# Will this change to a Trainium2 kernel pass its check?

The kernel runs 4 model parts in a row (aimv2, gmlpb, mamba370, rnnt) on the 8 cores of one Trainium2 chip. It is written with Tile and Bass and kept as a source tree under src/, which a build step joins into one file. The check builds it, runs it in the instruction-level simulator with the race detector on, and compares the outputs with a reference. The source before the change passes.

## The change

~~~diff
--- a/src/aimv2/attention.py
+++ b/src/aimv2/attention.py
@@ -43,8 +43,8 @@
         self.env.nc.tensor.transpose(out=self.back, in_=self.o[:], identity=self.env.consts.ident[:])
     def emit(self):
         self.env.nc.scalar.copy(out=self.out, in_=self.back.rearrange("p (c n) -> p c n", c=self.out.shape[1]))
-def pipelined(env, qkv, mix, tiles):
-    blocks = [Block(env, qkv, mix, i, 3 * (n % 2), (6, 7)) for n, i in enumerate(tiles)]
+def pipelined(env, qkv, jobs):
+    blocks = [Block(env, qkv, mix, i, 3 * (n % 2), (6, 7)) for n, (mix, i) in enumerate(jobs)]
     for b in blocks[:2]:
         b.scores()
         b.top_of_row()
@@ -64,8 +64,10 @@
         if n:
             blocks[n - 1].emit()
         b.divide()
+        yield n
     b.turn_back(b.ps[1])
     b.emit()
+    yield n + 1
 def in_background(env, qkv, mix, tiles):
     for i in tiles:
         b = Block(env, qkv, mix, i, 4, (7, 7))
--- a/src/aimv2/mlp.py
+++ b/src/aimv2/mlp.py
@@ -1,6 +1,6 @@
 from src.aimv2.config import DK, GROUP, HT, LOADS
 from src.common.env import ACT, ALU
-from src.common.tables import EXP_TANH, use
+from src.common.tables import EXP_TANH, LOG_EXP, use
 N = 96
 def silu_times(env, out, tmp, gate, up):
     nc = env.nc
@@ -35,7 +35,9 @@
                     w, m = self.w[m0 + i]
                     for k in range(DK):
                         nc.tensor.matmul(ps[:, j, i, :], w[:, j, k, 128 * m : 128 * m + 128], h2[:, k, :], start=k == 0, stop=k == DK - 1)
+            env.background("c", 1)
             silu_times(env, self.hid[:, m0 : m0 + GROUP, :], env.tile("act_ab")[:], ps[:, 0], ps[:, 1])
+        use(env, LOG_EXP)
         for _ in self.project(0, 3):
             pass
         return self.y0T
--- a/src/aimv2/mlp_tp.py
+++ b/src/aimv2/mlp_tp.py
@@ -30,7 +30,7 @@
                         yield
             silu_times(env, hid[:n, m, :], env.tile("act_c")[:n], *(p[:n].rearrange("p r c -> p (r c)") for p in ps))
             yield
-        banks, part = env.banks([5, 6]), env.tile("part_c")
+        banks, part = env.banks([4, 5]), env.tile("part_c")
         for d in range(DK):
             ps = banks.tile([128, CORES, C])
             for m, (_, n) in enumerate(TP_TILES):
--- a/src/aimv2/norm_in.py
+++ b/src/aimv2/norm_in.py
@@ -39,24 +39,23 @@
         for j, ps in enumerate(self.ps):
             at = 128 * (2 * pair + j)
             self.env.nc.vector.tensor_copy(out=self.qkv.hT[:, :, at : at + 128], in_=ps[:])
-    def run(self):
+    def run(self, before_last):
         env, qkv, pairs = self.env, self.qkv, TILES // 2
         use(env, LOG_EXP)
-        warm(env, 14)
+        warm(env, 11)
         for n in range(pairs):
             self.squares(n)
-            qkv.store()
             if n:
                 self.store(n - 1)
             self.scale(n)
             self.turn()
-            if n == 1:
+            if n == 0:
                 qkv.fold()
-            if n < 2:
-                warm(env, 5)
+            if n < 3:
+                warm(env, (6, 11, 4)[n])
             qkv.after_pair(n - 1)
+        before_last()
         self.store(pairs - 1)
-        qkv.store()
         qkv.after_pair(pairs - 1)
         qkv.store()
 def own_x(env, part):
--- a/src/aimv2/oproj.py
+++ b/src/aimv2/oproj.py
@@ -1,22 +1,26 @@
 from src.aimv2.config import D, DK, HEADS, PARTS
-from src.common.env import ALU
-from src.common.norms import rms_scale
+from src.common.env import ACT, ALU
+from src.common.norms import rsqrt
 def oproj(env, part, w_o, got, xT, vec, banks, rms_bank):
     nc, n = env.nc, PARTS[part][0]
     x2, xg, sq, rs, h2 = (env.tile(f"{k}_{part}") for k in ("x2", "xg", "sq", "rs", "h2"))
-    first = None
-    for bank, d0 in zip(banks, (0, DK // 2)):
-        ps = env.bank(bank, [128, DK // 2, n])
-        for d in range(DK // 2):
-            at = 128 * (d0 + d)
+    total, half, first = env.bank(rms_bank, [128, n]), DK // 2, None
+    for j in range(2):
+        ps, cut = env.bank(banks[j], [128, half, n]), slice(half * j, half * j + half)
+        for d in range(half):
+            at = 128 * (half * j + d)
             for k in range(HEADS):
                 nc.tensor.matmul(ps[:, d, :], w_o[:, k, at : at + 128], got[:, k, :], start=k == 0, stop=k == HEADS - 1)
-        cut = slice(d0, d0 + DK // 2)
         ins = nc.vector.tensor_tensor(out=x2[:, cut], in0=ps[:], in1=xT[:, cut], op=ALU.add)
         first = first or ins
+        nc.scalar.activation(out=sq[:, cut], in_=x2[:, cut], func=ACT.Square)
+        for d in range(half * j, half * j + half):
+            nc.vector.tensor_scalar(out=xg[:, d, :], in0=x2[:, d, :], scalar1=vec.col("g_m", d), scalar2=None, op0=ALU.mult)
     for d in range(DK):
-        nc.vector.tensor_scalar(out=xg[:, d, :], in0=x2[:, d, :], scalar1=vec.col("g_m", d), scalar2=None, op0=ALU.mult)
-    rms_scale(env, env.bank(rms_bank, [128, n])[:], sq[:], rs[:], x2[:], DK, D)
-    nc.vector.tensor_tensor(out=h2[:], in0=xg[:], in1=rs[:].unsqueeze(1).to_broadcast([128, DK, n]), op=ALU.mult)
+        nc.tensor.matmul(total[:], env.consts.ones[:], sq[:, d, :], start=d == 0, stop=d == DK - 1)
+    rsqrt(env, rs[:], total[:], 1.0 / D)
+    for j in range(2):
+        cut = slice(half * j, half * j + half)
+        nc.vector.tensor_tensor(out=h2[:, cut], in0=xg[:, cut], in1=rs[:].unsqueeze(1).to_broadcast([128, half, n]), op=ALU.mult)
     return x2, h2, first
 
--- a/src/aimv2/plan.py
+++ b/src/aimv2/plan.py
@@ -9,37 +9,37 @@
         "g_a16": Buf([128, DK], BF16, "start", "a_norm"),
         "g_a": Buf([128, DK], F32, "start", "a_norm"),
         "x_rs": Buf([128, 2], F32, "start", "a_norm", 4),
-        "hT": Buf([128, DK, T], BF16, "a_norm", "a_oproj"),
-        "w_qkv": Buf([128, 3, DK, E], BF16, "start", "a_oproj"),
-        "qT": Buf([128, T], BF16, "a_qkv", "m_in"),
-        "kT": Buf([128, T], BF16, "a_qkv", "m_in"),
-        "v": Buf([128, TILES, E], BF16, "a_qkv", "m_in"),
-        "att_p": Buf([128, T], BF16, "a_att", "m_in", 2),
-        "att_pt": Buf([128, TILES, 128], BF16, "a_att", "m_in", 2),
-        "att_s": Buf([128, 4], F32, "a_att", "m_in", 4),
-        "att_o": Buf([128, E], BF16, "a_att", "m_in", 2),
-        "w_o": Buf([128, HEADS, 1024], BF16, "a_norm", "m_in"),
+        "hT": Buf([128, DK, T], BF16, "a_norm", "a_att"),
+        "w_qkv": Buf([128, 3, DK, E], BF16, "start", "a_att"),
+        "qT": Buf([128, T], BF16, "a_qkv", "g_in"),
+        "kT": Buf([128, T], BF16, "a_qkv", "g_in"),
+        "v": Buf([128, TILES, E], BF16, "a_qkv", "g_in"),
+        "att_p": Buf([128, T], BF16, "a_att", "g_in", 2),
+        "att_pt": Buf([128, TILES, 128], BF16, "a_att", "g_in", 2),
+        "att_s": Buf([128, 4], F32, "a_att", "g_in", 4),
+        "att_o": Buf([128, E], BF16, "a_att", "g_in", 2),
+        "w_o": Buf([128, HEADS, 1024], BF16, "a_norm", "g_spat"),
         "w_dn0": Buf([128, HT, 512], BF16, "a_qkv", "a_mlp"),
         "w_dn1": Buf([128, HT, 512], BF16, "m_out", "end"),
         "hid_ab": Buf([128, HT, 96], BF16, "a_mlp", "end"),
         "act_ab": Buf([128, 2, 96], F32, "a_mlp", "a_mlp", 3),
-        "w_guC": Buf([128, 2, DK, 352], BF16, "m_mix", "r_mlp"),
-        "w_dnC": Buf([128, 3, 1024], BF16, "m_mix", "end"),
-        "h2_c_all": Buf([128, DK, 512], BF16, "m_mix", "r_mlp"),
-        "act_c": Buf([128, 512], F32, "r_rec", "end", 2),
-        "hid_c": Buf([128, 3, 512], BF16, "r_in", "end"),
+        "w_guC": Buf([128, 2, DK, 352], BF16, "g_out", "r_mlp"),
+        "w_dnC": Buf([128, 3, 1024], BF16, "g_out", "end"),
+        "h2_c_all": Buf([128, DK, 512], BF16, "g_out", "r_mlp"),
+        "act_c": Buf([128, 512], F32, "m_in", "end", 2),
+        "hid_c": Buf([128, 3, 512], BF16, "m_in", "end"),
         "part_c": Buf([128, 8, DK, 64], BF16, "r_mlp", "end"),
         "sums_c": Buf([128, 8, DK, 64], BF16, "r_mlp", "end"),
     }
     for i, (_, n) in enumerate(LOADS):
         b[f"w_gu{i}"] = Buf([128, 2, DK, 128 * n], BF16, "a_norm", "a_mlp")
-    for part, att, o, up, end in (("ab", "a_att", "a_oproj", "a_mlp", "end"), ("c", "a_oproj", "m_in", "m_mix", "end")):
+    for part, att, o, up, end in (("ab", "a_att", "a_oproj", "a_mlp", "end"), ("c", "a_att", "g_in", "m_in", "end")):
         n = PARTS[part][0]
         b |= {
             f"x_own_{part}": Buf([n, 1024], BF16, "a_norm", "a_att"),
-            f"xT_{part}": Buf([128, DK, n], BF16, "a_att", up),
+            f"xT_{part}": Buf([128, DK, n], BF16, "a_norm" if part == "ab" else "a_att", up),
             f"mix_{part}": Buf([128, HEADS, n], BF16, att, up),
-            f"got_{part}": Buf([128, HEADS, n], BF16, o, up),
+            f"got_{part}": Buf([128, HEADS, n], BF16, "start" if part == "ab" else o, up),
             f"x2_{part}": Buf([128, DK, n], F32, o, end),
             f"xg_{part}": Buf([128, DK, n], BF16, o, up),
             f"sq_{part}": Buf([128, DK, n], BF16, o, up),
@@ -49,5 +49,5 @@
         }
         for half in range(2):
             b[f"y0_{part}{half}"] = Buf([n, 512], BF16, "g_in" if part == "ab" else "r_in", "end")
-    return b | vectors.bufs("aimv2", 8, "start", "a_att", "m_in")
+    return b | vectors.bufs("aimv2", 8, "start", "a_att", "g_in")
 
--- a/src/aimv2/qkv.py
+++ b/src/aimv2/qkv.py
@@ -12,9 +12,9 @@
         self.gain16, self.gain = self.env.tile("g_a16"), self.env.tile("g_a")
         self.env.stream.load(self.gain16[:], self.env.ins["aimv2_g_a"].rearrange("(p k) -> p k", k=DK))
     def fold(self):
-        self.env.nc.vector.tensor_copy(out=self.gain[:], in_=self.gain16[:])
+        self.env.nc.gpsimd.tensor_copy(out=self.gain[:], in_=self.gain16[:])
         for k in range(DK):
-            self.env.nc.vector.tensor_scalar(out=self.w[:, :, k, :], in0=self.w[:, :, k, :], scalar1=self.gain[:, k : k + 1], scalar2=None, op0=ALU.mult)
+            self.env.nc.gpsimd.tensor_scalar(out=self.w[:, :, k, :], in0=self.w[:, :, k, :], scalar1=self.gain[:, k : k + 1], scalar2=None, op0=ALU.mult)
     def project(self, j, t0, n):
         nc, ps, dst = self.env.nc, self.banks.tile([128, 512]), (self.qT, self.kT)[j]
         for k in range(DK):
@@ -43,9 +43,8 @@
         self.banks = self.env.banks([6, 7])
         for tiles in (range(4), range(4, 8), range(8, 10)):
             self.value(tiles)
-        self.project(0, 512, 256)
+        self.project(0, 512, 512)
         self.store()
-    def query_c(self):
-        self.project(0, 768, 512)
+        self.project(0, 1024, 256)
         self.store()
 
--- a/src/aimv2/stages.py
+++ b/src/aimv2/stages.py
@@ -21,28 +21,27 @@
         for key, tiles in (("k", (2, 3)), ("q", (4, 5)), ("v", (6, 7, 8, 9))):
             qkv.load(key)
             norm.load(tiles)
-        self.vec.load()
         env.load_pid()
         own = {"ab": own_x(env, "ab")}
+        self.vec.load()
         self.mlp.load_up(0, 1)
-        self.w_o, self.mix = env.tile("w_o"), env.tile("mix_ab")
+        self.w_o, self.got, self.mix = env.tile("w_o"), env.tile("got_ab"), {p: env.tile(f"mix_{p}") for p in PARTS}
         env.stream.load(self.w_o[:], env.ins["aimv2_w_o"].rearrange("(k p) d -> p k d", p=128))
         own["c"] = own_x(env, "c")
-        self.mlp.load_up(1, 3)
-        norm.run()
-        pipelined(env, qkv, self.mix, PARTS["ab"][1])
-        self.vec.turn(7)
-        self.xT = {"ab": own_xT(env, "ab", own["ab"], 6), "c": own_xT(env, "c", own["c"], 7)}
+        self.mlp.load_up(1, 5)
+        self.xT = {}
+        norm.run(lambda: self.xT.update(ab=own_xT(env, "ab", own["ab"], 6)))
+        for n in pipelined(env, qkv, [(self.mix["ab"], i) for i in range(6)] + [(self.mix["c"], i) for i in (6, 7)]):
+            if n == 6:
+                exchange(env, [(self.got[:], self.mix["ab"][:])], rearrange="R p S k -> S p R k")
+        self.xT["c"] = own_xT(env, "c", own["c"], 3)
+        self.vec.turn(4)
     def cross(self):
-        env, got = self.env, self.env.tile("got_ab")
-        exchange(env, [(got[:], self.mix[:])], rearrange="R p S k -> S p R k")
-        self.qkv.query_c()
-        mix_c = env.tile("mix_c")
-        env.background.add("c", in_background(env, self.qkv, mix_c, PARTS["c"][1]))
-        env.background.add("c", self.rest_of_c(mix_c))
-        env.background("c", 3)
-        self.x2, self.h2, first = oproj(env, "ab", self.w_o, got, self.xT["ab"], self.vec, [0, 1], 2)
+        env = self.env
+        self.x2, self.h2, first = oproj(env, "ab", self.w_o, self.got, self.xT["ab"], self.vec, [0, 1], 2)
         env.stream.hold(first)
+        env.background.add("c", in_background(env, self.qkv, self.mix["c"], (8, 9)))
+        env.background.add("c", self.rest_of_c())
     def feed_forward(self):
         env = self.env
         env.y0T = self.mlp.run(self.h2, self.x2)
@@ -56,9 +55,9 @@
         yield from self.mlp.project(1, 7)
         send(env, "ab", rows(env, "ab", env.y0T, 1, 7), 1, "bg")
         yield
-    def rest_of_c(self, mix):
+    def rest_of_c(self):
         env, got = self.env, self.env.tile("got_c")
-        exchange(env, [(got[:], mix[:])], "bg", rearrange="R p S k -> S p R k")
+        exchange(env, [(got[:], self.mix["c"][:])], "bg", rearrange="R p S k -> S p R k")
         yield
         x2, h2, _ = oproj(env, "c", self.w_o, got, self.xT["c"], self.vec, [4, 5], 6)
         yield
--- a/src/mamba370/conv.py
+++ b/src/mamba370/conv.py
@@ -2,7 +2,7 @@
 from src.common.tables import SILU, use
 from src.mamba370.config import T, TAPS
 def conv(env, prm, u, c):
-    nc, ps = env.nc, env.bank(4 + c % 2, [128, T])
+    nc, ps = env.nc, env.bank(6 + c % 2, [128, T])
     use(env, SILU)
     for j in range(TAPS):
         nc.tensor.matmul(ps[:], prm.diag[:, c, j, :], u[:, c, j : j + T], start=j == 0, stop=j == TAPS - 1)
--- a/src/mamba370/plan.py
+++ b/src/mamba370/plan.py
@@ -13,7 +13,7 @@
         "m_heads": Buf([128, 3, MYH], F32, "g_in", "m_mix"),
         "m_small": Buf([128, 3, MYH], BF16, "g_in", "m_in"),
         "m_skip": Buf([128, 2, 128], BF16, "g_in", "m_mix"),
-        "m_w_o": Buf([128, INNER // 128, OUT], BF16, "g_in", "r_rec"),
+        "m_w_o": Buf([128, INNER // 128, OUT], BF16, "g_spat", "r_rec"),
         "m_junk": Buf([64, 512], BF16, "m_in", "m_in"),
         "m_rs": Buf([64, 1], F32, "m_in", "m_in"),
         "m_h_rows": Buf([64, 512], BF16, "m_in", "m_in"),
--- a/src/rnnt/plan.py
+++ b/src/rnnt/plan.py
@@ -3,15 +3,15 @@
 from src.rnnt.config import D, DK, HID, HT, SEQS, STEPS, T
 def bufs():
     b = vectors.bufs("rnnt", 32, "g_in", "r_in", "end")
-    for key, k, n, born, dies in (("w_in", DK, 1536, "g_in", "r_in"), ("w_back", DK, 1536, "g_in", "r_rec"), ("w_o", DK, D, "m_out", "end"), ("w_mup", DK, HID, "m_out", "end"), ("w_mdown", HT, D, "m_out", "end")):
+    for key, k, n, born, dies in (("w_in", DK, 1536, "g_out", "r_in"), ("w_back", DK, 1536, "g_out", "r_rec"), ("w_o", DK, D, "m_out", "end"), ("w_mup", DK, HID, "m_out", "end"), ("w_mdown", HT, D, "m_out", "end")):
         b[f"r_{key}"] = Buf([128, k, n], BF16, born, dies)
     for key in ("state", "r", "z", "n", "d"):
         b[f"r_{key}"] = Buf([128, DK, SEQS], F32, "r_rec", "r_rec", 2)
     for gate in "rz":
         b[f"r_drive_{gate}"] = Buf([128, 2, STEPS, DK, SEQS], BF16, "r_in", "r_rec")
     return b | {
-        "r_h0": Buf([SEQS, D], BF16, "g_in", "r_in"),
-        "r_b_in": Buf([1, 1536], BF16, "g_in", "r_in"),
+        "r_h0": Buf([SEQS, D], BF16, "g_out", "r_in"),
+        "r_b_in": Buf([1, 1536], BF16, "g_out", "r_in"),
         "r_h0T": Buf([128, DK, SEQS], BF16, "r_in", "r_rec"),
         "r_trail": Buf([128, DK, STEPS, SEQS], BF16, "r_rec", "end"),
         "r_x": Buf([128, DK, T], F32, "r_mlp", "end"),
--- a/src/schedule.py
+++ b/src/schedule.py
@@ -5,6 +5,7 @@
 from src.common.background import Background
 from src.common.env import Env
 from src.common.stream import Stream
+from src.common.warm import warm
 from src.gmlpb import plan as gmlpb_plan
 from src.gmlpb.stages import Gmlpb
 from src.mamba370 import plan as mamba_plan
@@ -24,36 +25,37 @@
             aimv2, gmlpb, mamba, rnnt = Aimv2(env), Gmlpb(env), Mamba(env), Rnnt(env)
             aimv2.attend()
             aimv2.cross()
-            aimv2.mlp.load_up(3, 6)
+            aimv2.mlp.load_up(5, 6)
             gmlpb.prm.load()
             gmlpb.prm.load_pos()
             aimv2.mlp.load_down(0)
             aimv2.feed_forward()
             mamba.prm.load()
             gmlpb.prm.load_out()
-            rnnt.prm.load()
             gmlpb.enter(aimv2.first_rows)
-            bg("c", 5)
+            bg("c", 1)
+            warm(env, 10, 0)
             gmlpb.project()
             bg.add("m", mamba.prm.prepare())
-            bg("c", 5)
             bg("m", 4)
+            bg("c", 1)
             gmlpb.spatial()
-            mamba.prm.load_out(0, 6)
+            mamba.prm.load_out(0, 8)
             bg.finish("m")
-            bg("c", 5)
             gmlpb.finish()
+            rnnt.prm.load()
             mamba.enter()
-            bg("c", 4)
+            bg("c", 1)
+            warm(env, 10, 0)
             mamba.scan()
-            mamba.prm.load_out(6, 16)
+            mamba.prm.load_out(8, 16)
             for _ in mamba.prm.prepare_out():
                 pass
-            bg("c", 1)
+            bg("c", 12)
             mamba.finish()
             rnnt.prm.fetch("w_o", "w_mup", "w_mdown")
             aimv2.mlp.load_down(1)
-            bg("c", 1)
+            bg("c", 3)
             bg.add("y2", mamba.rest())
             rnnt.recur()
             rnnt.finish()
~~~

## Review

The change moves buffer lifetimes, banks, background steps and the attention exchange. How does src/common/arena.py place buffers, and what does it do when two lifetimes overlap or the space runs out?

~~~text
$ cat -n src/common/arena.py | sed -n '1,48p'
1	from dataclasses import dataclass
2	from math import prod
3	from concourse import mybir
4	BF16, F32 = mybir.dt.bfloat16, mybir.dt.float32
5	LIMIT, BANK = 206 * 1024, 2048
6	@dataclass
7	class Buf:
8	    shape: list
9	    dtype: object
10	    born: str
11	    dies: str
12	    slots: int = 1
13	    @property
14	    def bytes(self):
15	        size = prod(self.shape[1:]) * (2 if self.dtype == BF16 else 4)
16	        return (size + 31) // 32 * 32 * self.slots
17	def place(bufs, stages):
18	    at, done = {}, []
19	    for name, b in sorted(bufs.items(), key=lambda kv: (-kv[1].bytes, kv[0])):
20	        lo, hi = stages.index(b.born), stages.index(b.dies)
21	        assert lo <= hi, name
22	        off = 0
23	        for o, size, l, h in sorted(done):
24	            if l <= hi and lo <= h and o < off + b.bytes and off < o + size:
25	                off = o + size
26	        at[name] = off
27	        done.append((off, b.bytes, lo, hi))
28	    top = max(o + s for o, s, _, _ in done)
29	    assert top <= LIMIT, f"SBUF plan needs {top} of {LIMIT} bytes"
30	    return at
31	class Arena:
32	    def __init__(self, env, stages, bufs):
33	        self.bufs, self.at, self.count = bufs, place(bufs, stages), {}
34	        self.sbuf, self.psum = env.pool("arena"), env.psum_pool("banks")
35	    def tile(self, name, shape=None):
36	        b, n = self.bufs[name], self.count.get(name, 0)
37	        self.count[name] = n + 1
38	        off = self.at[name] + b.bytes // b.slots * (n % b.slots)
39	        return self.sbuf.tile(list(shape or b.shape), b.dtype, offset=off, name=f"{name}_{n}")
40	    def bank(self, i, shape, dtype=F32):
41	        n = self.count[i] = self.count.get(i, 0) + 1
42	        return self.psum.tile(list(shape), dtype, offset=BANK * i, name=f"bank{i}_{n}")
43	class Banks:
44	    def __init__(self, arena, banks):
45	        self.arena, self.banks, self.n = arena, list(banks), 0
46	    def tile(self, shape, dtype=F32):
47	        self.n += 1
48	        return self.arena.bank(self.banks[(self.n - 1) % len(self.banks)], shape, dtype)
~~~

How does src/schedule.py order the stages and name the phases?

~~~text
$ cat -n src/schedule.py | sed -n '1,62p'
1	from concourse import mybir
2	from src.aimv2 import plan as aimv2_plan
3	from src.aimv2.stages import Aimv2
4	from src.common import consts, vectors
5	from src.common.background import Background
6	from src.common.env import Env
7	from src.common.stream import Stream
8	from src.gmlpb import plan as gmlpb_plan
9	from src.gmlpb.stages import Gmlpb
10	from src.mamba370 import plan as mamba_plan
11	from src.mamba370.stages import Mamba
12	from src.rnnt import plan as rnnt_plan
13	from src.rnnt.stages import Rnnt
14	E = mybir.EngineType
15	STAGES = "start a_norm a_qkv a_att a_oproj a_mlp g_in g_spat g_out m_in m_mix m_out r_in r_rec r_mlp end".split()
16	def run(tc, ins, outs):
17	    bufs = consts.BUFS | aimv2_plan.bufs() | gmlpb_plan.bufs() | mamba_plan.bufs() | rnnt_plan.bufs()
18	    with Env(tc, ins, outs, STAGES, bufs) as env:
19	        env.stream, env.background = Stream(env), Background()
20	        bg = env.background
21	        with tc.manual_schedule(engines={E.PE, E.Activation, E.DVE, E.SP}):
22	            vectors.clear_rows(env, ("aimv2", "gmlpb", "mamba", "rnnt"))
23	            env.consts = consts.Consts(env)
24	            aimv2, gmlpb, mamba, rnnt = Aimv2(env), Gmlpb(env), Mamba(env), Rnnt(env)
25	            aimv2.attend()
26	            aimv2.cross()
27	            aimv2.mlp.load_up(3, 6)
28	            gmlpb.prm.load()
29	            gmlpb.prm.load_pos()
30	            aimv2.mlp.load_down(0)
31	            aimv2.feed_forward()
32	            mamba.prm.load()
33	            gmlpb.prm.load_out()
34	            rnnt.prm.load()
35	            gmlpb.enter(aimv2.first_rows)
36	            bg("c", 5)
37	            gmlpb.project()
38	            bg.add("m", mamba.prm.prepare())
39	            bg("c", 5)
40	            bg("m", 4)
41	            gmlpb.spatial()
42	            mamba.prm.load_out(0, 6)
43	            bg.finish("m")
44	            bg("c", 5)
45	            gmlpb.finish()
46	            mamba.enter()
47	            bg("c", 4)
48	            mamba.scan()
49	            mamba.prm.load_out(6, 16)
50	            for _ in mamba.prm.prepare_out():
51	                pass
52	            bg("c", 1)
53	            mamba.finish()
54	            rnnt.prm.fetch("w_o", "w_mup", "w_mdown")
55	            aimv2.mlp.load_down(1)
56	            bg("c", 1)
57	            bg.add("y2", mamba.rest())
58	            rnnt.recur()
59	            rnnt.finish()
60	            gmlpb.emit()
61	            for name in ("rest", "c"):
62	                bg.finish(name)
~~~

Arena places by stage lifetime and asserts a 206 * 1024 byte limit; schedule.py lists 16 stages and runs PE, Activation, DVE and SP under manual_schedule. How does src/aimv2/stages.py order attention, exchange and the background part before the change?

~~~text
$ cat -n src/aimv2/stages.py | sed -n '1,70p'
1	from src.aimv2.attention import in_background, pipelined
2	from src.aimv2.config import PARTS
3	from src.aimv2.emit import rows, send
4	from src.aimv2.mlp import Mlp
5	from src.aimv2.mlp_tp import MlpTp
6	from src.aimv2.norm_in import NormIn, own_x, own_xT
7	from src.aimv2.oproj import oproj
8	from src.aimv2.qkv import Qkv
9	from src.common.exchange import exchange
10	from src.common.vectors import Vectors
11	class Aimv2:
12	    def __init__(self, env):
13	        self.env, ins = env, env.ins
14	        self.vec = Vectors(env, "aimv2", [("g_m", ins["aimv2_g_m"], 128)])
15	        self.qkv, self.mlp = Qkv(env), Mlp(env)
16	    def attend(self):
17	        env, qkv = self.env, self.qkv
18	        norm = NormIn(env, qkv)
19	        norm.load([0, 1])
20	        qkv.load_gain()
21	        for key, tiles in (("k", (2, 3)), ("q", (4, 5)), ("v", (6, 7, 8, 9))):
22	            qkv.load(key)
23	            norm.load(tiles)
24	        self.vec.load()
25	        env.load_pid()
26	        own = {"ab": own_x(env, "ab")}
27	        self.mlp.load_up(0, 1)
28	        self.w_o, self.mix = env.tile("w_o"), env.tile("mix_ab")
29	        env.stream.load(self.w_o[:], env.ins["aimv2_w_o"].rearrange("(k p) d -> p k d", p=128))
30	        own["c"] = own_x(env, "c")
31	        self.mlp.load_up(1, 3)
32	        norm.run()
33	        pipelined(env, qkv, self.mix, PARTS["ab"][1])
34	        self.vec.turn(7)
35	        self.xT = {"ab": own_xT(env, "ab", own["ab"], 6), "c": own_xT(env, "c", own["c"], 7)}
36	    def cross(self):
37	        env, got = self.env, self.env.tile("got_ab")
38	        exchange(env, [(got[:], self.mix[:])], rearrange="R p S k -> S p R k")
39	        self.qkv.query_c()
40	        mix_c = env.tile("mix_c")
41	        env.background.add("c", in_background(env, self.qkv, mix_c, PARTS["c"][1]))
42	        env.background.add("c", self.rest_of_c(mix_c))
43	        env.background("c", 3)
44	        self.x2, self.h2, first = oproj(env, "ab", self.w_o, got, self.xT["ab"], self.vec, [0, 1], 2)
45	        env.stream.hold(first)
46	    def feed_forward(self):
47	        env = self.env
48	        env.y0T = self.mlp.run(self.h2, self.x2)
49	    def first_rows(self):
50	        self.env.y0_rows = rows(self.env, "ab", self.env.y0T, 0, 3)
51	        self.env.background.add("rest", self.rest())
52	    def rest(self):
53	        env = self.env
54	        send(env, "ab", env.y0_rows, 0, "bg")
55	        yield
56	        yield from self.mlp.project(1, 7)
57	        send(env, "ab", rows(env, "ab", env.y0T, 1, 7), 1, "bg")
58	        yield
59	    def rest_of_c(self, mix):
60	        env, got = self.env, self.env.tile("got_c")
61	        exchange(env, [(got[:], mix[:])], "bg", rearrange="R p S k -> S p R k")
62	        yield
63	        x2, h2, _ = oproj(env, "c", self.w_o, got, self.xT["c"], self.vec, [4, 5], 6)
64	        yield
65	        self.tp = MlpTp(env)
66	        self.tp.load()
67	        yield from self.tp.run(x2, h2)
68	        for half in range(2):
69	            send(env, "c", rows(env, "c", self.tp.y0T, half, 5), half, "bg")
70	            yield
~~~

Those lines show the exchange of mix_ab after attention, query_c, then the background part, with mix_c created late; the change creates mix_c before norm.run and adds tiles 6 and 7 to the pipeline. Open hazards: placement, banks, exchange order, background counts. How does in_background end, and how many steps does one block take?

~~~text
$ cat -n src/aimv2/attention.py | sed -n '69,85p'
69	def in_background(env, qkv, mix, tiles):
70	    for i in tiles:
71	        b = Block(env, qkv, mix, i, 4, (7, 7))
72	        b.scores()
73	        b.top_of_row()
74	        yield
75	        b.exp()
76	        yield
77	        b.turn()
78	        yield
79	        b.values()
80	        b.inverse()
81	        b.divide()
82	        yield
83	        b.turn_back(b.ps[1])
84	        b.emit()
85	        yield
~~~

Each background block yields five times. How does src/common/background.py count a step?

~~~text
$ grep -rnE . src/common/background.py
1:class Background:
2:    def __init__(self):
3:        self.chains = {}
4:    def add(self, name, gen):
5:        self.chains.setdefault(name, []).append(gen)
6:    def __call__(self, name, n=1):
7:        chain = self.chains.get(name, [])
8:        while n and chain:
9:            try:
10:                next(chain[0])
11:                n -= 1
12:            except StopIteration:
13:                chain.pop(0)
14:    def finish(self, name):
15:        self(name, 10**6)
~~~

A step skips finished generators. Which banks and how many steps does the tensor parallel MLP of part c take in src/aimv2/mlp_tp.py?

~~~text
$ cat -n src/aimv2/mlp_tp.py | sed -n '1,47p'
1	from concourse import bass
2	from src.aimv2.config import DK, TP, TP_TILES
3	from src.aimv2.mlp import silu_times
4	from src.common.env import ALU
5	from src.common.exchange import exchange
6	from src.common.tokens import C, CORES
7	class MlpTp:
8	    def __init__(self, env):
9	        self.env = env
10	    def load(self):
11	        env, ins = self.env, self.env.ins
12	        self.w, self.w_dn = env.tile("w_guC"), env.tile("w_dnC")
13	        for j, key in enumerate(("gate", "up")):
14	            env.stream.load(self.w[:, j], ins[f"aimv2_w_{key}"][:, bass.ds(env.pid * TP, TP)].rearrange("(k p) h -> p k h", p=128))
15	        for m, (h0, n) in enumerate(TP_TILES):
16	            env.stream.load(self.w_dn[:n, m, :], ins["aimv2_w_down"][bass.ds(env.pid * TP + h0, n), :])
17	    def run(self, x2, h2):
18	        env, nc = self.env, self.env.nc
19	        h_all = env.tile("h2_c_all")
20	        flat = h_all[:].rearrange("p a b -> p (a b)").rearrange("p (r k n) -> p r k n", r=CORES, k=DK)
21	        exchange(env, [(flat, h2[:])], "bg", repeat="R p k n -> S p R k n")
22	        yield
23	        hid = env.tile("hid_c")
24	        for m, (h0, n) in enumerate(TP_TILES):
25	            ps = [env.bank(b, [128, CORES, C]) for b in (4, 5)]
26	            for j in range(2):
27	                for k in range(DK):
28	                    nc.tensor.matmul(ps[j][:n], self.w[:, j, k, h0 : h0 + n], flat[:, :, k, :], start=k == 0, stop=k == DK - 1)
29	                    if k % 4 == 3:
30	                        yield
31	            silu_times(env, hid[:n, m, :], env.tile("act_c")[:n], *(p[:n].rearrange("p r c -> p (r c)") for p in ps))
32	            yield
33	        banks, part = env.banks([5, 6]), env.tile("part_c")
34	        for d in range(DK):
35	            ps = banks.tile([128, CORES, C])
36	            for m, (_, n) in enumerate(TP_TILES):
37	                nc.tensor.matmul(ps[:], self.w_dn[:n, m, 128 * d : 128 * d + 128], hid[:n, m, :], start=m == 0, stop=m == 2)
38	            nc.scalar.copy(out=part[:, :, d, :], in_=ps[:])
39	            yield
40	        sums, self.y0T = env.tile("sums_c"), env.tile("y0T_c")
41	        exchange(env, [(sums[:], part[:])], "bg", rearrange="R p S d n -> S p R d n")
42	        yield
43	        ps = env.bank(4, [128, DK, C])
44	        for r in range(CORES):
45	            nc.tensor.matmul(ps[:], env.consts.ident[:], sums[:, r], start=r == 0, stop=r == CORES - 1)
46	        nc.vector.tensor_tensor(out=self.y0T[:], in0=ps[:], in1=x2[:], op=ALU.add)
47	        yield
~~~

Where else is background stepped?

~~~text
$ grep -rnE 'background|bg\(' src
src/aimv2/stages.py:1:from src.aimv2.attention import in_background, pipelined
src/aimv2/stages.py:41:        env.background.add("c", in_background(env, self.qkv, mix_c, PARTS["c"][1]))
src/aimv2/stages.py:42:        env.background.add("c", self.rest_of_c(mix_c))
src/aimv2/stages.py:43:        env.background("c", 3)
src/aimv2/stages.py:51:        self.env.background.add("rest", self.rest())
src/aimv2/attention.py:69:def in_background(env, qkv, mix, tiles):
src/schedule.py:5:from src.common.background import Background
src/schedule.py:19:        env.stream, env.background = Stream(env), Background()
src/schedule.py:20:        bg = env.background
src/schedule.py:36:            bg("c", 5)
src/schedule.py:39:            bg("c", 5)
src/schedule.py:40:            bg("m", 4)
src/schedule.py:44:            bg("c", 5)
src/schedule.py:47:            bg("c", 4)
src/schedule.py:52:            bg("c", 1)
src/schedule.py:56:            bg("c", 1)
src/gmlpb/stages.py:13:        env, bg = self.env, self.env.background
src/gmlpb/stages.py:18:            bg("prep", 1)
src/gmlpb/stages.py:23:        env, prm, bg = self.env, self.prm, self.env.background
src/rnnt/recur.py:5:    nc, trail, bg = env.nc, env.tile("r_trail"), env.background
src/rnnt/recur.py:32:        bg("y2", 1)
src/rnnt/recur.py:33:        bg("c", 1)
src/rnnt/mlp.py:5:    nc, col, banks, bg = env.nc, prm.vec.col, env.banks([0, 1, 2, 3]), env.background
~~~

No gmlpb line steps chain c, so the steps are those of mlp.run, schedule.py and rnnt. What constants fix the sizes needed for the offsets?

~~~text
$ grep -rnE '^[A-Z][A-Z0-9_, ]* = ' src
src/aimv2/config.py:2:T, D, DK = 1280, 1024, 8
src/aimv2/config.py:3:HEADS, E = 8, 128
src/aimv2/config.py:4:HID, HT, TP = 2816, 22, 352
src/aimv2/config.py:5:SCALE = 0.088388348
src/aimv2/config.py:6:CHUNKS = [(0, 512), (512, 512), (1024, 256)]
src/aimv2/config.py:7:TILES = T // 128
src/aimv2/config.py:8:PARTS = {"ab": (A + B, range(0, 6)), "c": (C, range(6, 10))}
src/aimv2/config.py:9:TP_TILES = [(0, 128), (128, 128), (256, 96)]
src/aimv2/config.py:10:GROUP = 2
src/aimv2/config.py:11:LOADS = [(0, 4), (4, 4), (8, 4), (12, 4), (16, 4), (20, 2)]
src/aimv2/norm_in.py:9:DVE_SQUARES = (3, 7)
src/aimv2/mlp.py:4:N = 96
src/aimv2/attention.py:5:HALF = TILES // 2
src/schedule.py:14:E = mybir.EngineType
src/schedule.py:15:STAGES = "start a_norm a_qkv a_att a_oproj a_mlp g_in g_spat g_out m_in m_mix m_out r_in r_rec r_mlp end".split()
src/common/tokens.py:1:CORES = 8
src/common/tokens.py:2:A, B, C = 64, 32, 64
src/common/tokens.py:3:B0, C0 = CORES * A, CORES * (A + B)
src/common/tokens.py:4:SEQ = 60
src/common/arena.py:4:BF16, F32 = mybir.dt.bfloat16, mybir.dt.float32
src/common/arena.py:5:LIMIT, BANK = 206 * 1024, 2048
src/common/stream.py:2:SYNC = mybir.DependencyInfo(mybir.DependencyClass.Sync, mybir.DependencyReason.DATA)
src/common/tables.py:1:LOG_EXP, EXP_TANH = "natural_log_exp_and_others", "exp_and_others"
src/common/tables.py:2:GELU, SILU, SIGMOID = "gelu_apprx_tanh_and_others", "silu_and_others", "sigmoid_and_others"
src/common/consts.py:3:LAST = "end"
src/common/consts.py:4:BUFS = {
src/common/env.py:4:ALU, ACT, AX = mybir.AluOpType, mybir.ActivationFunctionType, mybir.AxisListType
src/common/exchange.py:3:GROUP = [list(range(CORES))]
src/common/shards.py:1:ALL = ("core_a", "core_b", "hbm")
src/gmlpb/config.py:1:T, D, DK = 768, 512, 4
src/gmlpb/config.py:2:HALF, MY, P = 1536, 192, 96
src/gmlpb/config.py:3:TILES = T // 128
src/gmlpb/config.py:4:EPS = 1e-05
src/gmlpb/plan.py:4:N = 96
src/gmlpb/out.py:4:N = A + B
src/mamba370/config.py:1:T, D, DK = 512, 512, 4
src/mamba370/config.py:2:HEADS, MYH, E, N = 32, 4, 64, 128
src/mamba370/config.py:3:VAL, INNER, OUT = 256, 2048, 1024
src/mamba370/config.py:4:COLS = {"val": (0, 256), "pg": (256, 256), "gate": (512, 256), "dt": (768, 4)}
src/mamba370/config.py:5:WIDTH = 772
(55 lines in all)
~~~

HT 22 over GROUP 2 gives 11 loop turns, and two blocks give 10 steps, so the eleventh turn of mlp.run reaches rest_of_c and creates got_c, born g_in in the changed plan. Step 13, which creates w_guC, falls before gmlpb.spatial, though its plan says g_out. What do the lines of docs say on a tile at an explicit offset that overlaps an earlier tile?

~~~text
$ grep -rnE 'offset=|overlap|released' docs
(library or docs, not printed)
~~~

The grep pointed to docs/trainium-docs/programming-models/02-tile.md, lines 48 to 65, on tile offsets. What happens there to an old tile's use that comes after a write of a newer tile on the same bytes?

~~~text
$ cat -n docs/trainium-docs/programming-models/02-tile.md | sed -n '46,66p'
(library or docs, not printed)
~~~

The page at 02-tile.md says a first write waits for the last use of earlier tiles on its bytes. Placement gives m_w_o 0 to 32768 and part_c, born r_mlp, 0 to 8192; turns 11, 1, 1, 1, 12, 3 make 29 steps, and step 29 writes part_c before recur. Is m_w_o still read in mamba.rest?

~~~text
$ cat -n src/mamba370/stages.py | sed -n '1,48p'
1	from src.common.exchange import exchange
2	from src.mamba370.conv import conv
3	from src.mamba370.decay import Decay
4	from src.mamba370.emit import emit
5	from src.mamba370.mix import Mix
6	from src.mamba370.norm_in import norm_in
7	from src.mamba370.out import OutProj, own_tokens
8	from src.mamba370.params import Params
9	from src.mamba370.project import Project
10	class Mamba:
11	    def __init__(self, env):
12	        self.env, self.prm = env, Params(env)
13	    def enter(self):
14	        env = self.env
15	        h, y1T = norm_in(env)
16	        self.h_all, self.y1T_all = env.tile("m_h_all"), env.tile("m_y1T_all")
17	        exchange(env, [(self.h_all[:], h[:])], repeat="R p k n -> S p R k n")
18	        exchange(env, [(self.y1T_all[:], y1T[:])], repeat="R p k n -> S p R k n")
19	    def scan(self):
20	        env, prm = self.env, self.prm
21	        p = Project(env, prm, self.h_all)
22	        p.step_sizes()
23	        for c in (2, 3):
24	            p.channels(c)
25	        d = Decay(env, prm, p.dt)
26	        for c in (0, 1):
27	            p.channels(c)
28	        d.by_row()
29	        for c in (2, 3, 0, 1):
30	            conv(env, prm, p.u, c)
31	        m = Mix(env, prm, p, d)
32	        m.pairs()
33	        for c in (4, 5):
34	            p.channels(c)
35	        m.values()
36	        self.x = own_tokens(env, self.y1T_all)
37	        m.heads()
38	        self.got = env.tile("m_got")
39	        exchange(env, [(self.got[:], m.send[:])], rearrange="R p c S n -> S p R c n")
40	    def finish(self):
41	        self.out = OutProj(self.env, self.prm, self.got, self.x)
42	        for _ in self.out.half(0):
43	            pass
44	        self.env.y2T = self.out.y2T
45	    def rest(self):
46	        yield from self.out.half(1)
47	        emit(self.env, self.env.y2T)
48	        yield
~~~

mamba.rest runs half(1) of OutProj. Which matmuls in src/mamba370/out.py read m_w_o, and in which generator step?

~~~text
$ cat -n src/mamba370/out.py | sed -n '1,32p'
1	from concourse import bass
2	from src.common.env import ALU
3	from src.common.norms import rms_scale
4	from src.common.tokens import A, SEQ
5	from src.mamba370.config import DK, INNER, T
6	KT = INNER // 128
7	def own_tokens(env, y1T_all):
8	    nc, x, nat = env.nc, env.tile("m_x"), env.tile("m_y1T_nat")
9	    nc.gpsimd.tensor_copy(out=nat[:].rearrange("p k (r n) -> p r k n", n=A), in_=y1T_all[:])
10	    pid = nc.vector.partition_id()
11	    steps = nat[:, :, :480].rearrange("p k (i s) -> p k i s", s=48)
12	    for k in range(DK):
13	        nc.vector.tensor_copy(out=x[:, k, :SEQ].rearrange("p (i j) -> p i j", j=6), in_=steps[:, k, :, bass.ds(pid * 6, 6)])
14	    nc.vector.tensor_copy(out=x[:, :, SEQ:], in_=nat[:, :, bass.ds(pid * 4 + 480, 4)])
15	    return x
16	class OutProj:
17	    def __init__(self, env, prm, got, x):
18	        self.env, self.prm, self.x, self.y2T = env, prm, x, env.tile("y2T")
19	        sq, self.rs = env.tile("m_sq"), env.tile("m_rs_o")
20	        self.flat = got[:].rearrange("p r c n -> p (r c) n")
21	        rms_scale(env, env.bank(0, [128, A])[:], sq[:], self.rs[:], self.flat, KT, INNER)
22	    def half(self, j):
23	        nc, ps, y = self.env.nc, self.env.bank(1 if j == 0 else 7, [128, DK, A]), self.env.tile("m_y")
24	        for d in range(DK):
25	            at = 128 * (DK * j + d)
26	            for k in range(KT):
27	                nc.tensor.matmul(ps[:, d, :], self.prm.w_o[:, k, at : at + 128], self.flat[:, k, :], start=k == 0, stop=k == KT - 1)
28	            yield
29	        ins = nc.vector.tensor_tensor(out=y[:], in0=ps[:], in1=self.rs[:].unsqueeze(1).to_broadcast([128, DK, A]), op=ALU.mult)
30	        if j == 0:
31	            self.env.stream.hold(ins)
32	        nc.vector.tensor_tensor(out=self.y2T[:, DK * j : DK * j + DK, :], in0=y[:], in1=self.x[:], op=ALU.add)
~~~

Which engines does one turn of src/rnnt/recur.py use before it steps chain y2 at line 32?

~~~text
$ cat -n src/rnnt/recur.py | sed -n '1,34p'
1	from src.common.env import ACT, ALU
2	from src.common.tables import SIGMOID, use
3	from src.rnnt.config import DK, SEQS, STEPS
4	def recur(env, prm, drive):
5	    nc, trail, bg = env.nc, env.tile("r_trail"), env.background
6	    use(env, SIGMOID)
7	    old = prm.h0T[:]
8	    for i in range(STEPS):
9	        prev = prm.h0T[:] if i == 0 else trail[:, :, i - 1, :]
10	        at = slice(SEQS * i, SEQS * i + SEQS)
11	        back = {}
12	        for gate, g0, bank in (("r", 0, 1), ("n", 8, 0), ("z", 4, 3)):
13	            ps = env.bank(bank, [128, DK, SEQS])
14	            back[gate] = ps[:]
15	            if gate != "n":
16	                for j in range(2):
17	                    nc.tensor.matmul(ps[:], env.consts.ident[:], drive[gate][:, j, i], start=j == 0, stop=False)
18	            for g in range(DK):
19	                for k in range(DK):
20	                    nc.tensor.matmul(ps[:, g, :], prm.w_back[:, k, 128 * (g0 + g) : 128 * (g0 + g) + 128], prev[:, k, :], start=gate == "n" and g == k == 0, stop=g == k == DK - 1)
21	        r, n, z, d, state = (env.tile(f"r_{k}") for k in ("r", "n", "z", "d", "state"))
22	        nc.scalar.activation(out=r[:], in_=back["r"], func=ACT.Sigmoid)
23	        nc.vector.tensor_tensor(out=n[:], in0=back["n"], in1=r[:], op=ALU.mult)
24	        nc.vector.tensor_tensor(out=n[:], in0=n[:], in1=drive["n"][:, :, at], op=ALU.add)
25	        nc.scalar.activation(out=n[:], in_=n[:], func=ACT.Tanh)
26	        nc.scalar.activation(out=z[:], in_=back["z"], func=ACT.Sigmoid)
27	        nc.vector.tensor_tensor(out=d[:], in0=old, in1=n[:], op=ALU.subtract)
28	        nc.vector.tensor_tensor(out=d[:], in0=d[:], in1=z[:], op=ALU.mult)
29	        nc.vector.tensor_tensor(out=trail[:, :, i, :], in0=d[:], in1=n[:], op=ALU.add)
30	        nc.vector.tensor_tensor(out=state[:], in0=d[:], in1=n[:], op=ALU.add)
31	        old = state[:]
32	        bg("y2", 1)
33	        bg("c", 1)
34	    return trail
~~~

The lines show that recur uses PE, Activation and DVE each turn and steps mamba.rest at line 32, whose half(1) reads all k of m_w_o. Still open: the norm run's banks against bank 6 of own_xT, the banks of Mix and Project, and the collective's entry order. Does the check meet the wait cycle on part_c?

## Verdict

1. The change steps chain c 11 times in mlp.run (HT 22, GROUP 2), then 1, 1, 1, 12 and 3 times before recur: 29 steps. Blocks 8 and 9 take 10, rest_of_c through the h2 exchange 3, the three TP_TILES 15. Step 29 is thus the first projection step of mlp_tp.py line 38, before recur.
2. Before, 3+5+5+5+4+1+1 gave 24 steps; ten turns of recur ended at 34, so part_c was first written after recur.
3. part_c is still born r_mlp, m_w_o dies r_rec. place() puts m_w_o (32768 bytes) at 0 and part_c (8192) at 0 also. The Tile page says a first write waits for the last use of earlier tiles there.
4. That last use is half(1) of mamba.rest, stepped from recur line 32 by PE, one d each turn. The Activation copy into part_c stands ahead of the sigmoids of recur; PE's second turn needs trail, which DVE makes from them. PE cannot reach the remaining m_w_o matmuls: a cycle under the manual order.
5. got_c is made at step 11, after the oproj that reads got_ab. w_guC, h2_c_all and w_dnC are made at step 13, after step 12, the last reader of w_o. These close.
6. Still open: bank 6 in norm.run, scan's banks against pending bank 4, and collective entry. They weigh less.

Forecast: deadlock.

## The check

~~~text
tile_stack_aimv2_gmlpb_mamba370_rnnt.py: 50 modules, 1547 lines
E   concourse.bass_interp.DeadlockException: Deadlock detected!
E   Tile part_c_0_2570 (needed by I-2575, InstTensorCopy from src/aimv2/mlp_tp.py:38) is waiting for a slot of tag 'offset=0 bytes=8192 bufs=1 align_bytes=32' of pool 'arena' (bufs=1); live tiles on the bytes of that tag's free slots: m_w_o_0_2007.
E   If tiles on the same bytes must be live at the same time, give one of them other bytes, for example with offset= or a larger ring window.
Core 0 deadlocked waiting for tile slot part_c_0_2570 (space=SB, bytes=1048576, tag=Some("offset=0 bytes=8192 bufs=1 align_bytes=32_arena_95")) in I-2575
(cores stuck: [0]; every core's waits and its program are in check.log)
1 failed
~~~

## Finding the cause

The check refuses the build: part_c waits for bytes that m_w_o holds, which is the predicted cycle. Stepping chain c once less before recur would put the copy in the first turn, still ahead of later m_w_o matmuls. Does an earlier born stage for part_c remove the shared bytes?

The message names part_c at offset 0, needed by the copy at src/aimv2/mlp_tp.py:38, and m_w_o live there. The changed schedule steps chain c 11 times in mlp.run and 1+1+1+12+3 times before recur. Step 29 is the first turn over d, so it writes part_c before recur, while src/aimv2/plan.py still says r_mlp. The arena therefore sees no overlap with m_w_o, which dies at r_rec, and puts both at 0. The last reads of m_w_o are the matmuls of OutProj.half(1), stepped from recur line 32. PE gets to those after the first turn only after sigmoids that stand behind the copy on Activation. Step 29 falls in the new bg("c", 3), after the new bg("c", 12), and the plan was left without a matching stage for part_c.

~~~diff
--- a/src/aimv2/plan.py
+++ b/src/aimv2/plan.py
@@ -28,7 +28,7 @@
         "h2_c_all": Buf([128, DK, 512], BF16, "g_out", "r_mlp"),
         "act_c": Buf([128, 512], F32, "m_in", "end", 2),
         "hid_c": Buf([128, 3, 512], BF16, "m_in", "end"),
-        "part_c": Buf([128, 8, DK, 64], BF16, "r_mlp", "end"),
+        "part_c": Buf([128, 8, DK, 64], BF16, "r_in", "end"),
         "sums_c": Buf([128, 8, DK, 64], BF16, "r_mlp", "end"),
     }
     for i, (_, n) in enumerate(LOADS):
~~~

The arena places part_c at 132096, likely clear of m_w_o, r_w_back and the recurrence tiles, and the plan stays below 210944 bytes. sums_c takes offset 0, but its step 37 follows the last m_w_o matmul, so it likely blocks nothing. The build likely completes and the check likely passes.

~~~text
tile_stack_aimv2_gmlpb_mamba370_rnnt.py: 50 modules, 1547 lines
Relative error of output 0 in the simulator: 3.546e-03
Relative error of output 1 in the simulator: 5.557e-03
Relative error of output 2 in the simulator: 7.281e-03
Relative error of output 3 in the simulator: 8.580e-03
1 passed
~~~

## Why

The changed schedule steps chain c 29 times before rnnt.recur, so the first copy into part_c (src/aimv2/mlp_tp.py:38) precedes recur, while src/aimv2/plan.py still has part_c born at r_mlp. As m_w_o dies at r_rec, the arena let the two share bytes. The copy waits for the last m_w_o matmuls, in OutProj.half(1), stepped by the turns of recur; later turns need sigmoids that stand behind the copy on Activation. Tile's scheduler refused the build, naming part_c and m_w_o. With only part_c's birth moved to r_in, the check passed; no run varied the step counts alone.

In these runs the build failed where part_c was written before the last m_w_o reads on shared bytes, and held where that write came after them or the plan's stages kept the two apart.

Read before the verdict: src/common/arena.py:1-48, src/schedule.py:1-62, src/aimv2/stages.py:1-70, src/aimv2/attention.py:69-85, src/aimv2/mlp_tp.py:1-47, docs/trainium-docs/programming-models/02-tile.md:46-66, src/mamba370/stages.py:1-48, src/mamba370/out.py:1-32, src/rnnt/recur.py:1-34.
